# Will this change to a Trainium2 kernel pass its check?

The kernel runs 3 model parts in a row (wan, longf, mobilellm) on the 8 cores of one Trainium2 chip. It is written with Tile and Bass and kept as a source tree under src/, which a build step joins into one file. The check builds it, runs it in the instruction-level simulator with the race detector on, and compares the outputs with a reference. The source before the change passes.

## The change

~~~diff
--- a/src/common/exchange.py
+++ b/src/common/exchange.py
@@ -29,7 +29,7 @@
 class Net:
     def __init__(self, tc):
         self.tc, self.nc, self.open, self.shared = tc, tc.nc, {}, {}
-        self.lines, self.turn, self.pairs = 0, 0, [[], []]
+        self.lines, self.turn, self.pairs, self.owed = 0, 0, [[], []], []
     def _peer(self, arm, rank, to, n):
         p = get_cc_xor_peer_info(arm.logical, rank ^ to, node_id_4=arm.node_id_4)
         return dict(pid=p.peer_pid, routing_id=p.peer_routing_id, dma_engine_mask=_mask(p.peer_dma_mask, n))
@@ -70,7 +70,10 @@
             engine.clobber_nop([engine.lower_ap(d if _is_ap(d) else d[:]) for d in t.dsts])
             engine.nop().then_inc(here, 1)
         t.dsts = []
+    def owe(self, name):
+        self.owed.append(name)
     def retire(self, engine, *names):
+        names, self.owed = [*self.owed, *names], []
         ts = [self.open.pop(name) for name in names]
         srcs, gone = [s for t in ts for s in t.srcs], self.local(f"gone_{engine.engine.name}")
         with self.tc.tile_critical(done={(gone, 1): srcs}):
--- a/src/common/softmax.py
+++ b/src/common/softmax.py
@@ -15,12 +15,14 @@
     nc = ctx.nc
     nc.vector.reciprocal(st[:, 3:4], st[:, 2:3])
     nc.vector.tensor_scalar(p, p, st[:, 3:4], None, op0=ALU.mult)
-def flip(ctx, ring, p, blocks, out, copy):
+def transposes(ctx, ring, p, blocks):
     nc, m, n = ctx.nc, p.shape[0], blocks[0][1]
     ps = ctx.banks.take(ring, (128, len(blocks), m), BF16)
     for b, (a, _) in enumerate(blocks):
         nc.tensor.transpose(ps[:n, b, :], p[:, a:a + n], ctx.consts.ident[:m, :m])
-    copy(out, ps[:n, :, :])
+    return ps[:n, :, :]
+def flip(ctx, ring, p, blocks, out, copy):
+    copy(out, transposes(ctx, ring, p, blocks))
 def masked_scores(ctx, ps, q, keys, mask):
     nc, m = ctx.nc, ps.shape[0]
     for k, at, n in keys:
--- a/src/wan/attention.py
+++ b/src/wan/attention.py
@@ -1,13 +1,13 @@
 from src.common.matmul import accumulate
 from src.common.order import pipeline
-from src.common.softmax import divide, exponents, flip
+from src.common.softmax import divide, exponents, transposes
 from src.common.types import F32
 from src.common.vectors import wide
 from src.wan.config import HEADS, T
-S, TR, AV = (4, 6), (3,), (2,)
+S, TR, AV = (4, 6), (2, 3), (1,)
 def attend(ctx, keys, values, mix):
     nc, a, vec = ctx.nc, ctx.arena, ctx.vecs["wan"]
-    q, rq, ps, p, pT, st, out = a["qT"], a["rq"], {}, {}, {}, {}, {}
+    q, rq, ps, p, flipped, pT, st, out = a["qT"], a["rq"], {}, {}, {}, {}, {}, {}
     def scores(u):
         t, i = divmod(u, HEADS)
         ps[u] = ctx.banks.take(S, (128, 1024), F32)
@@ -19,8 +19,10 @@
         exponents(ctx, ps[u][:], p[u][:], st[u], rq[:, t:t + 1])
     def turn(u):
         divide(ctx, p[u][:], st[u])
+        flipped[u] = transposes(ctx, TR, p[u][:], [(128 * b, 128) for b in range(8)])
+    def copy(u):
         pT[u] = a.next("pT")
-        flip(ctx, TR, p[u][:], [(128 * b, 128) for b in range(8)], pT[u][:], nc.vector.tensor_copy if u % 3 == 2 else nc.scalar.copy)
+        (nc.vector.tensor_copy if u % 3 == 2 else nc.scalar.copy)(pT[u][:], flipped[u])
     def sums(u):
         t, i = divmod(u, HEADS)
         g, j = divmod(i, 4)
@@ -32,5 +34,5 @@
         if i in (3, 5):
             g, n = i // 4, i % 4 + 1
             nc.vector.tensor_add(mix[t][:, 4 * g:4 * g + n, :], out[g][:, 0:n, :], wide(vec.col("b_v", 4 * g, n), 128))
-    yield from pipeline(2 * HEADS, (0, scores), (1, weights), (2, turn), (4, keep), (3, sums))
+    yield from pipeline(2 * HEADS, (5, keep), (0, scores), (4, sums), (1, weights), (2, turn), (3, copy))
 
--- a/src/wan/layer.py
+++ b/src/wan/layer.py
@@ -26,8 +26,6 @@
     for t in range(2):
         ln1.residual(ctx, t, res[t])
         yield
-    start.source_products(ctx)
-    yield
 def keys(ctx, fetch_more):
     a, nc, vec = ctx.arena, ctx.nc, ctx.vecs["early"]
     sq, sums = a.next("sq"), []
@@ -40,10 +38,8 @@
     t = proj.post_key_sums(ctx, "kstat", sq, "kstat", "kstat_in")
     ctx.stream.hold(ctx.net, t)
     ctx.stream.ahead(2)
-    start.memory_rows(ctx)
+    start.more_vectors(ctx)
     start.source_vectors(ctx)
-    ctx.stream.ahead(3)
-    start.more_vectors(ctx)
     fetch_more()
     yield
     rk = a.next("rk")
@@ -71,14 +67,18 @@
     yield
 def source_positions(ctx):
     yield from start.memory(ctx)
+    start.source_products(ctx)
+    yield
     yield from source.project(ctx)
     ctx.source_sent = source.send(ctx)
+    yield
 def before_out(ctx):
     yield from mod.land(ctx, 24, ctx.nc.tensor)
     mod.biases(ctx)
     yield
+def source_norm(ctx):
     yield from source.finish(ctx, ctx.source_sent)
-    ctx.net.retire(ctx.nc.vector, "source")
+    ctx.net.owe("source")
     yield
 def run(ctx, clear_first, fetch_more, prepare, half_done):
     a, net, nc = ctx.arena, ctx.net, ctx.nc
@@ -88,27 +88,27 @@
     k, v, small = keys(ctx, fetch_more), values(ctx, clear_first), after_keys(ctx, res)
     play((k, 1), (small, 1), (k, HEADS + 1), (small, 1), (v, 2), (k, None), (v, None), (small, 1), (queries(ctx), None), (small, None))
     ctx.stream.hold(net, ctx.arrivals[-1])
-    drain(mod.own_part(ctx, ["w_mod_b.0", "w_mod_b.1"]), source_positions(ctx))
     ctx.vecs["wan"].turn(TURN)
     proj.query_scale(ctx, "q", ctx.q_sums, a["qstat"], a["qstat_in"], a["rq"])
-    pieces = before_out(ctx)
+    own, pieces, gate, keep = mod.own_part(ctx, ["w_mod_b.0", "w_mod_b.1"]), source_positions(ctx), before_out(ctx), source_norm(ctx)
     for t in ctx.arrivals[:3]:
         net.land(t, nc.tensor)
     k_tiles = [a["k_own"], *ctx.k_in]
     v_rows = [v[:, t, :] for v in (a["v_own"], *ctx.v_in) for t in range(2)]
     mix, xb, cq, stat, stat_in, rc = ([a.next(n) for _ in range(2)] for n in ("mixT", "x1", "cqT", "cstat", "cstat_in", "rc"))
     look = attention.attend(ctx, k_tiles, v_rows, mix)
-    out = [reduce.attention_out(ctx, t, "w_o", mix[t], xb[t], "in_o", half_res=res[t], scale=2, bias_row=0) for t in range(2)]
+    out = [reduce.attention_out(ctx, t, ((0,), (0, 1))[t], "w_o", mix[t], xb[t], "in_o", half_res=res[t], scale=2, bias_row=0) for t in range(2)]
     query = [cross.queries(ctx, t, xb[t], cq[t], stat[t], stat_in[t]) for t in range(2)]
     play((look, 3))
     for t in ctx.arrivals[3:]:
         net.land(t, nc.tensor)
-    play((look, 1), (pieces, 1), (look, 1), (pieces, 1), (look, 1), (pieces, 1), (look, 3), (pieces, 1), (look, 1), (pieces, None), (out[0], 1), (look, 1), (out[0], 1), (look, 1), (out[0], 1), (look, 1), (out[0], 1), (look, 1),
-         (out[0], 1), (look, 1), (out[0], 1), (look, None), (out[0], 1), (query[0], 1))
+    play((look, 2), (own, 2), (look, 1), (own, None), (pieces, 1), (look, 1), (pieces, 2), (look, 1), (pieces, 2), (look, 1), (pieces, 1), (look, 1),
+         (pieces, 1), (look, 1), (gate, None), (pieces, 1), (look, 1), (pieces, 1), (out[0], 1), (look, 1), (pieces, 1), (out[0], 1), (look, 1), (pieces, None), (out[0], 1), (look, 1),
+         (out[0], 1), (look, 1), (keep, 1), (out[0], 1), (look, None), (keep, 1), (out[0], 1), (keep, None), (out[0], 1), (query[0], 1))
     net.retire(nc.tensor, "k_near", "k_far", "k_hop", "v_near", "v_far", "v_hop")
     mix2, xb2 = [a.next("mixT") for _ in range(2)], [a.next("x2") for _ in range(2)]
     seek = [cross.attend(ctx, t, cq[t], stat[t], stat_in[t], rc[t], mix2[t]) for t in range(2)]
-    out2 = [reduce.attention_out(ctx, t, "w_co", mix2[t], xb2[t], "in_co", res=xb[t], bias_row=2) for t in range(2)]
+    out2 = [reduce.attention_out(ctx, t, (0, 1), "w_co", mix2[t], xb2[t], "in_co", res=xb[t], bias_row=2) for t in range(2)]
     h2 = [a.next("h2T") for _ in range(2)]
     norm = [ffn.norm(ctx, xb2[t], h2[t]) for t in range(2)]
     play((query[0], 1), (out[1], 1), (query[0], 2), (out[1], 1), (query[0], 1), (out[1], 1), (seek[0], 1), (out[1], 1), (seek[0], 3),
--- a/src/wan/mod.py
+++ b/src/wan/mod.py
@@ -41,7 +41,7 @@
     nc.vector.tensor_add(a["mods"][:, at:at + RANKS * n], ps[:], ctx.vecs["b_mod"].col("b_mod", at, RANKS * n))
     i = 0 if at == 0 else 1
     nc.vector.tensor_scalar(a["mod_plus"][:, i, :], mod(ctx, 3 * i + 1, 0, KT), 1.0, None, op0=ALU.add)
-    ctx.net.retire(nc.vector, f"mod{n}")
+    ctx.net.owe(f"mod{n}")
     yield
 def biases(ctx):
     nc, a, vec = ctx.nc, ctx.arena, ctx.vecs["wan"]
--- a/src/wan/plan.py
+++ b/src/wan/plan.py
@@ -11,17 +11,17 @@
         Buf("b_vrows", (72, 128), BF16, s, s), Buf("b_vcols", (128, 72), F32, s, "w_att"),
         Buf("e_vrows", (24, 128), BF16, s, "w_mod"), Buf("e_vcols", (128, 24), F32, s, "w_q"),
         Buf("w_vrows", (96, 128), BF16, s, "w_mem"), Buf("w_vcols", (128, 96), F32, s, "w_down"),
-        Buf("s_vrows", (8, 128), BF16, s, "w_mem"), Buf("s_vcols", (128, 8), F32, s, "w_mem"),
-        Buf("bg", (128, 12), F32, s, "w_q"), Buf("gg", (128, 2), F32, s, "w_mem"), Buf("bg_source", (128, 2), F32, s, "w_mem"),
+        Buf("s_vrows", (8, 128), BF16, s, "w_att"), Buf("s_vcols", (128, 8), F32, s, "w_att"),
+        Buf("bg", (128, 12), F32, s, "w_q"), Buf("gg", (128, 2), F32, s, "w_att"), Buf("bg_source", (128, 2), F32, s, "w_att"),
         Buf("mod_own", (128, 6), F32, s, "w_att", copies=2), Buf("mod_rows", (6, 128), F32, s, "w_att", copies=2),
         Buf("mods_rows", (48, 128), F32, s, "w_att", copies=2), Buf("mods", (128, 72), F32, s, "w_down"),
         Buf("mod_plus", (128, 2, KT), F32, s, "w_up"), Buf("mod_bias", (128, 3, KT), F32, s, "w_down"),
         *(Buf(f"x_rows{t}", (128, 1536), BF16, s, "w_q") for t in range(2)), Buf("hello", (1, 8), F32, s, "m_out", copies=2), Buf("n_rows", (128, 2, 1536), BF16, s, "w_mod"),
         Buf("bn", (128, 2, 3, 6), F32, s, s), Buf("mv", (128, 2, 2), F32, s, s),
         Buf("nT", (128, 2, KT, 128), BF16, s, "w_mod"),
-        Buf("mem_rows", (128, 2, 1536), BF16, s, "w_mem"), Buf("memT", (128, KT, MEM), BF16, "w_q", "w_mem"),
+        Buf("memT", (128, KT, MEM), BF16, "w_att", "w_att"),
         Buf("ck_part", (128, 2, MEM), BF16, "w_mem", "w_att"), Buf("cv_part", (128, 2, 192), BF16, "w_mem", "w_att"),
-        Buf("ck_sq", (128, 2, MEM), BF16, "w_mem", "w_mem"), Buf("ck_sum", (1, MEM), F32, "w_mem", "w_att"), Buf("ck_sums", (8, MEM), F32, s, "w_att"),
+        Buf("ck_sq", (128, 2, MEM), BF16, "w_att", "w_att"), Buf("ck_sum", (1, MEM), F32, "w_mem", "w_att"), Buf("ck_sums", (8, MEM), F32, s, "w_att"),
         Buf("x0h", (128, KT, 128), BF16, s, "w_cross", copies=2), Buf("x2h", (128, 2, KT, 128), BF16, "w_up", "l_in"),
         Buf("hT", (128, 2, KT, 128), BF16, "w_mod", "w_q"),
         Buf("cs_rows", (128, 2, 2, 64), BF16, s, "w_kv"), Buf("cs_twice", (128, 2, 2, 128), BF16, s, "w_kv"),
@@ -44,7 +44,7 @@
         Buf("in_o", (128, 4, 128), BF16, "w_q", "w_cross", copies=6),
         Buf("in_co", (128, 4, 128), BF16, "w_att", "w_up", copies=6),
         Buf("in_down", (128, 4, 128), BF16, "w_ln2", "l_qkv", copies=6),
-        Buf("cqT", (128, 6, 128), BF16, "w_att", "w_ln2", copies=2), Buf("csq", (128, 6, 128), BF16, "w_att", "w_cross", copies=1),
+        Buf("cqT", (128, 6, 128), BF16, "w_cross", "w_ln2", copies=2), Buf("csq", (128, 6, 128), BF16, "w_cross", "w_cross", copies=1),
         Buf("cstat", (128, 1), F32, s, "w_down", copies=2), Buf("cstat_in", (128, 1), F32, s, "w_down", copies=2),
         Buf("rc", (128, 1), F32, s, "w_down", copies=2),
         Buf("mean", (128, 128), F32, "w_ln2", "w_up", copies=2), Buf("rstd", (128, 128), F32, "w_ln2", "w_up", copies=2),
@@ -64,6 +64,7 @@
     for c in range(2):
         at = bass.ds(rank * 768 + 3072 + 384 * c, 384)
         out.append(Load(f"w_mod_b.{c}", ((0, 128, (12, 384)), None, tall(ins["wan_w_mod"], at))))
+    out.append(Load("w_mem", ((0, 128, (2, 1536)), None, ins["wan_mem"].rearrange("(t p) d -> p t d", p=128))))
     out.append(Load("w_ckv", ((0, 128, (12, 192)), None, tall(ins["wan_w_ck"], slice(0, 192))),
                     ((12 * 192, 128, (12, 192)), None, tall(ins["wan_w_cv"], slice(0, 192)))))
     for w in ("w_o", "w_cq", "w_co"):
--- a/src/wan/proj.py
+++ b/src/wan/proj.py
@@ -41,7 +41,7 @@
     nc, a = ctx.nc, ctx.arena
     ctx.net.land(t, nc.vector)
     nc.vector.tensor_add(out[:], a[stat][:], a[stat_in][:])
-    ctx.net.retire(nc.vector, name)
+    ctx.net.owe(name)
     rsqrt(ctx, out[:], out[:], D, EPS)
 def row_sums(ctx, ring, name, sq, stat, stat_in, tokens):
     nc = ctx.nc
@@ -54,7 +54,7 @@
     nc = ctx.nc
     ctx.net.land(t, nc.vector)
     nc.vector.tensor_add(out[:], stat[:], stat_in[:])
-    ctx.net.retire(nc.vector, name)
+    ctx.net.owe(name)
     rsqrt(ctx, out[:], out[:], D, EPS, factor=SCALE)
 def values(ctx, weight, src, out):
     nc = ctx.nc
--- a/src/wan/reduce.py
+++ b/src/wan/reduce.py
@@ -2,11 +2,10 @@
 from src.common.residual import share_and_add
 from src.common.types import ACT, F32
 from src.wan.mod import mod
-ACC = (0, 1)
-def attention_out(ctx, t, weight, mix, xb, recv, half_res=None, res=None, scale=None, bias_row=0):
+def attention_out(ctx, t, ring, weight, mix, xb, recv, half_res=None, res=None, scale=None, bias_row=0):
     nc, bias = ctx.nc, ctx.arena["mod_bias"]
     def product(c):
-        ps = ctx.banks.take(ACC, (128, 4, 128), F32)
+        ps = ctx.banks.take(ring, (128, 4, 128), F32)
         for j in range(4):
             m = 4 * c + j
             w, at = ctx.stream.get(f"{weight}.{m // 6}", shape=(6, 768)), 128 * (m % 6)
--- a/src/wan/source.py
+++ b/src/wan/source.py
@@ -3,7 +3,7 @@
 from src.common.norms import rsqrt
 from src.common.types import ACT, F32
 from src.wan.config import D, EPS, KT, MEM
-ACC = (0, 1, 2, 3)
+ACC = (0,)
 COLS = 192
 def project(ctx):
     nc, a, vec = ctx.nc, ctx.arena, ctx.vecs["source"]
@@ -18,6 +18,7 @@
     ps = ctx.banks.take(ACC, (1, MEM), F32)
     accumulate(nc, ps[:], [(ctx.consts.ones[:n, 0:1], sq[:n, j, :]) for j, n in enumerate((128, 64))])
     nc.vector.tensor_copy(a["ck_sum"][:], ps[:])
+    yield
     for t in range(2):
         ps = ctx.banks.take(ACC, (128, COLS), F32)
         accumulate(nc, ps[:], [(mem[:, k, 128 * t:128 * t + 128], wv[:, k, :]) for k in range(KT)])
@@ -41,7 +42,7 @@
 def finish(ctx, sent):
     nc, a = ctx.nc, ctx.arena
     ctx.net.land(sent, nc.vector)
-    ps = ctx.banks.take((3,), (128, MEM), F32)
+    ps = ctx.banks.take(ACC, (128, MEM), F32)
     nc.tensor.matmul(ps[:], ctx.consts.exact_ones[:RANKS, :], a["ck_sums"][:], start=True, stop=True)
     rk = a.next("rk")
     rsqrt(ctx, rk[:], ps[:], D, EPS)
--- a/src/wan/start.py
+++ b/src/wan/start.py
@@ -2,11 +2,11 @@
 from src.common.transpose import rows_to_cols
 from src.common.vectors import Vectors
 from src.wan.config import KT
-RING = (4, 5, 6, 7)
+RING, BESIDE = (4, 5, 6, 7), (0,)
 def tokens(ctx):
     for t in range(2):
         x = ctx.arena[f"x_rows{t}"]
-        fetch(ctx, ctx.nc.sync, f"x{t}", [(x[:], ctx.ins["wan_x"][128 * t:128 * t + 128, :])], [x])
+        fetch(ctx, ctx.nc.scalar, f"x{t}", [(x[:], ctx.ins["wan_x"][128 * t:128 * t + 128, :])], [x])
 def inputs(ctx):
     nc, a, ins = ctx.nc, ctx.arena, ctx.ins
     fetch(ctx, nc.scalar, "cond", [(a["cond_rows"][:], ins["wan_cond"].rearrange("o (t p) -> (o t) p", p=128))], [a["cond_rows"]])
@@ -26,7 +26,7 @@
     ctx.nc.vector.tensor_mul(ctx.arena["bg"][:, 0:12], v.col("b_q", 0, 12), v.col("g_qn", 0, 12))
 def source_products(ctx):
     nc, a, v = ctx.nc, ctx.arena, ctx.vecs["source"]
-    v.turn(RING)
+    v.turn(BESIDE)
     nc.vector.tensor_mul(a["gg"][:], v.col("g_ckn", 0, 2), v.col("g_cqn", 0, 2))
     nc.vector.tensor_mul(a["bg_source"][:], v.col("b_ck", 0, 2), a["gg"][:])
 def rotary(ctx):
@@ -39,13 +39,11 @@
         out = a[("cosT", "sinT")[i]]
         for t in range(2):
             rows_to_cols(ctx, RING, twice[:, i, t, :], 1, lambda k0, n, ps: nc.vector.tensor_copy(out[:, 128 * t:128 * t + 128], ps[:, 0, :]))
-def memory_rows(ctx):
-    rows = ctx.arena["mem_rows"]
-    fetch(ctx, ctx.nc.sync, "mem", [(rows[:], ctx.ins["wan_mem"].rearrange("(t p) d -> p t d", p=128))], [rows])
 def memory(ctx):
-    nc, a = ctx.nc, ctx.arena
+    nc, rows = ctx.nc, ctx.stream.get("w_mem", shape=(2, 1536))
     for t in range(2):
-        cols = a["memT"][:, :, 128 * t:128 * t + 128]
-        rows_to_cols(ctx, RING, a["mem_rows"][:, t], KT, lambda k0, n, ps: nc.scalar.copy(cols[:, k0:k0 + n, :], ps[:, :, :]), 6)
-        yield
+        for part in range(2):
+            cols = ctx.arena["memT"][:, 6 * part:6 * part + 6, 128 * t:128 * t + 128]
+            rows_to_cols(ctx, BESIDE, rows[:, t, 768 * part:768 * part + 768], 6, lambda k0, n, ps: nc.scalar.copy(cols, ps[:, :, :]), 6)
+            yield
 
~~~

## Review

The diff moves several calls of retire in src/wan/layer.py, src/wan/mod.py and src/wan/proj.py to a new list, owed, that the next retire on any engine empties. This read, from that hunk, is to find out: which semaphore does retire count, who waits on it, and what frees the tiles of an exchange?

~~~text
$ cat -n src/common/exchange.py | sed -n '25,104p'
25	    srcs: list
26	def _mask(full, n):
27	    bits = [b for b in range(16) if full >> b & 1][:n]
28	    return sum(1 << b for b in bits)
29	class Net:
30	    def __init__(self, tc):
31	        self.tc, self.nc, self.open, self.shared = tc, tc.nc, {}, {}
32	        self.lines, self.turn, self.pairs = 0, 0, [[], []]
33	    def _peer(self, arm, rank, to, n):
34	        p = get_cc_xor_peer_info(arm.logical, rank ^ to, node_id_4=arm.node_id_4)
35	        return dict(pid=p.peer_pid, routing_id=p.peer_routing_id, dma_engine_mask=_mask(p.peer_dma_mask, n))
36	    def local(self, name):
37	        if name not in self.shared:
38	            self.shared[name] = self.tc.alloc_semaphore("net_" + name)
39	        return self.shared[name]
40	    def line(self, name):
41	        self.lines += 1
42	        return Line(*(self.tc.alloc_semaphore(f"{name}{self.lines}_{end}", fresh=True) for end in ("recv", "sent")))
43	    def post(self, name, table, dsts, srcs, after=None, line=None):
44	        nc = self.nc
45	        sends = {r: table(r) for r in range(RANKS)}
46	        arrive = {r: sum(s.count(q) for q in sends for s in sends[q] if s.to == r) for r in range(RANKS)}
47	        leave = {r: sum(s.count(r) for s in sends[r]) for r in range(RANKS)}
48	        line = line or self.line(name)
49	        all_in, all_out = max(arrive.values()), max(leave.values())
50	        line.arrived, line.left = line.arrived + all_in, line.left + all_out
51	        t = Transfer(line, line.arrived, line.left, dsts, srcs)
52	        posted = self.local("posted")
53	        with self.tc.tile_critical(done={(posted, 1): srcs + dsts}):
54	            if after is not None:
55	                nc.gpsimd.wait_ge(after.line.recv, after.arrive)
56	            for arm in nc.gpsimd.switch_core_id(n=N_ARMS):
57	                r = arm.logical % RANKS
58	                for s in sends[r]:
59	                    nc.gpsimd.remote_dma(s.out, s.src, remote_sem=line.recv, local_sem=line.sent, **self._peer(arm, r, s.to, s.count(r)))
60	                for sem, short in ((line.recv, all_in - arrive[r]), (line.sent, all_out - leave[r])):
61	                    if short:
62	                        nc.gpsimd.sem_inc(sem, short)
63	            nc.gpsimd.nop().then_inc(posted, 1)
64	        self.open[name] = t
65	        return t
66	    def land(self, t, engine):
67	        here = self.local(f"here_{engine.engine.name}")
68	        with self.tc.tile_critical(done={(here, 1): t.dsts}):
69	            engine.wait_ge(t.line.recv, t.arrive)
70	            engine.clobber_nop([engine.lower_ap(d if _is_ap(d) else d[:]) for d in t.dsts])
71	            engine.nop().then_inc(here, 1)
72	        t.dsts = []
73	    def retire(self, engine, *names):
74	        ts = [self.open.pop(name) for name in names]
75	        srcs, gone = [s for t in ts for s in t.srcs], self.local(f"gone_{engine.engine.name}")
76	        with self.tc.tile_critical(done={(gone, 1): srcs}):
77	            for t in ts:
78	                engine.wait_ge(t.line.sent, t.leave)
79	            engine.clobber_nop([engine.lower_ap(s if _is_ap(s) else s[:]) for s in srcs])
80	            engine.nop().then_inc(gone, 1)
81	    def clear(self, tiles):
82	        cleared = self.local("cleared")
83	        with self.tc.tile_critical(done={(cleared, 1): tiles}):
84	            for t in tiles:
85	                last = self.nc.gpsimd.memset(t[:], 0.0)
86	            last.then_inc(cleared, 1)
87	            self.nc.gpsimd.wait_ge(cleared, 1)
88	    def hello(self, arena):
89	        dst, src = arena.next("hello"), arena.next("hello")
90	        self.nc.gpsimd.memset(src[:], 0.0)
91	        return self.swap("hello", dst, src)
92	    def swap(self, name, dst, src, line=None):
93	        return self.post(name, lambda r: [Send(r ^ 1, dst[:], src[:])], [dst], [src], line=line)
94	    def pair_lines(self, n):
95	        mine = self.pairs[self.turn]
96	        self.turn = 1 - self.turn
97	        while len(mine) < n:
98	            mine.append(self.line("pair"))
99	        return mine[:n]
100	    def gather(self, name, near, far, hop, src):
101	        far_t = self.post(name + "_far", lambda r: [Send(r ^ 4, far[:], src[:])], [far], [src])
102	        near_t = self.post(name + "_near", lambda r: [Send(r ^ 2, near[:], src[:])], [near], [src])
103	        return name, far, hop, near_t, far_t
104	    def forward(self, gathered):
~~~

The lines show that retire waits on each transfer's sent count and then frees its source tiles; pair_lines reuses lines in two alternating sets. From those names, this grep is to find out: where does each retire, pair_lines, swap, post and land stand, and on which engine?

~~~text
$ grep -rnE 'retire\(|pair_lines|\.swap\(|\.post\(|\.land\(|share_and_add|stat_swap|line=' src
src/wan/proj.py:39:    return ctx.net.swap(name, a[stat_in], a[stat])
src/wan/proj.py:42:    ctx.net.land(t, nc.vector)
src/wan/proj.py:44:    ctx.net.retire(nc.vector, name)
src/wan/proj.py:52:    return ctx.net.swap(name, stat_in, stat)
src/wan/proj.py:55:    ctx.net.land(t, nc.vector)
src/wan/proj.py:57:    ctx.net.retire(nc.vector, name)
src/wan/reduce.py:2:from src.common.residual import share_and_add
src/wan/reduce.py:25:    yield from share_and_add(ctx, f"{weight}{t}", "part", recv, 3, product, finish, add)
src/wan/cross.py:35:    ctx.sums[t] = ctx.net.swap(f"cq{t}", stat_in, stat)
src/wan/output.py:19:    return ctx.net.post("y0", table, [hold[:, :]], [src])
src/wan/layer.py:21:    drain(mod.land(ctx, 0, ctx.nc.tensor))
src/wan/layer.py:77:    yield from mod.land(ctx, 24, ctx.nc.tensor)
src/wan/layer.py:81:    ctx.net.retire(ctx.nc.vector, "source")
src/wan/layer.py:96:        net.land(t, nc.tensor)
src/wan/layer.py:105:        net.land(t, nc.tensor)
src/wan/layer.py:108:    net.retire(nc.tensor, "k_near", "k_far", "k_hop", "v_near", "v_far", "v_hop")
src/wan/source.py:40:    return ctx.net.post("source", table, [ck, cv, sums], [a["ck_part"], a["cv_part"], a["ck_sum"]])
src/wan/source.py:43:    ctx.net.land(sent, nc.vector)
src/wan/mod.py:33:    ctx.mod_sent = n, dst, ctx.net.post(f"mod{n}", lambda r: [Send(q, dst[n * r:n * r + n, :], rows[0:n], 8) for q in range(RANKS)], [dst], [rows])
src/wan/mod.py:37:    ctx.net.land(t, engine)
src/wan/mod.py:44:    ctx.net.retire(nc.vector, f"mod{n}")
src/wan/ffn.py:4:from src.common.residual import share_and_add
src/wan/ffn.py:76:    yield from share_and_add(ctx, "w_down", "part", "in_down", 6, product, finish, add, lag=1)
src/mobilellm/handover.py:15:    return ctx.net.post("m_in", table, [dst], [blocks])
src/mobilellm/handover.py:19:    ctx.net.land(sent, nc.scalar)
src/mobilellm/handover.py:44:    return ctx.net.post("m_rows", table, [dst], [src])
src/mobilellm/layer.py:25:    ctx.m_rows_sent.append(ctx.net.post(f"y2{c}", table, [hold], [y]))
src/mobilellm/layer.py:31:    ctx.m_share_sent = ctx.net.post("y2share", table, [both], [share])
src/mobilellm/layer.py:34:    ctx.net.land(ctx.m_share_sent, nc.vector)
src/mobilellm/layer.py:37:        ctx.net.land(t, ctx.nc.sync)
src/mobilellm/layer.py:44:    net.land(ctx.m_sent, nc.tensor)
src/mobilellm/layer.py:45:    net.retire(nc.tensor, "m_in", "m_rows")
src/mobilellm/layer.py:47:    net.retire(nc.tensor, "m_kv")
src/mobilellm/layer.py:48:    net.land(rows_sent, nc.vector)
src/mobilellm/sublayer.py:3:from src.common.residual import share_and_add
src/mobilellm/sublayer.py:27:    yield from share_and_add(ctx, "m_o", "m_part", "m_in_o", 3, product, finish, add)
src/mobilellm/sublayer.py:89:    both = share_and_add(ctx, "m_down", "m_part", "m_in_d", 2, product, finish, add, lag=1)
src/mobilellm/qkv.py:46:    ctx.m_sent = ctx.net.post("m_kv", table, list(ctx.m_kv_in), [kv])
src/schedule.py:48:                ctx.net.land(t, nc.sync)
src/schedule.py:52:    ctx.net.retire(nc.sync, *list(ctx.net.open))
(65 lines in all)
~~~

Lines of src/wan, src/mobilellm and src/schedule.py came out, 65 lines in all, cut before src/common. src/wan/reduce.py:25 enters share_and_add from src/common/residual.py, and the change alters the ring of product. The read is to find out: which sent-count waits and retires does share_and_add make?

~~~text
$ cat -n src/common/residual.py | sed -n '1,60p'
1	def share_and_add(ctx, name, part_buf, recv_buf, chunks, product, finish, add, lag=3):
2	    net, lines, sent, late = ctx.net, ctx.net.pair_lines(chunks), [], None
3	    def send(c, ps):
4	        part, recv = ctx.arena.next(part_buf), ctx.arena.next(recv_buf)
5	        finish(c, part, ps)
6	        sent.append((part, recv, net.swap(f"{name}.{c}", recv, part, lines[c])))
7	    def join(c):
8	        part, recv, t = sent[c]
9	        net.land(t, ctx.nc.vector)
10	        add(c, part, recv)
11	    for c in range(chunks + 1 + lag):
12	        ps = product(c) if c < chunks else None
13	        if late is not None:
14	            send(c - 1, late)
15	        late = ps
16	        if c > lag:
17	            join(c - lag - 1)
18	        if c == chunks + lag:
19	            net.retire(ctx.nc.vector, *(f"{name}.{i}" for i in range(chunks)))
20	        yield
~~~

The diff moves memT, ck_sq, cqT, csq and s_vrows to other stages and drops mem_rows. The next read, from the Buf hunks in src/wan/plan.py, is to find out: which stages follow which, and which streamed loads stand where in the list of loads beside the new w_mem?

~~~text
$ cat -n src/wan/plan.py | sed -n '1,80p'
1	from concourse import bass
2	from src.common.arena import Buf
3	from src.common.stream import Load, tall
4	from src.common.types import BF16, F32
5	from src.wan.config import FF_OWN, KT, MEM, T, UP_TILES
6	STAGES = ["w_start", "w_mod", "w_kv", "w_q", "w_mem", "w_att", "w_cross", "w_ln2", "w_up", "w_down", "w_out"]
7	def bufs():
8	    s = "w_start"
9	    return [
10	        Buf("cond_rows", (12, 128), BF16, s, s), Buf("condT", (128, 12), BF16, s, "w_att"),
11	        Buf("b_vrows", (72, 128), BF16, s, s), Buf("b_vcols", (128, 72), F32, s, "w_att"),
12	        Buf("e_vrows", (24, 128), BF16, s, "w_mod"), Buf("e_vcols", (128, 24), F32, s, "w_q"),
13	        Buf("w_vrows", (96, 128), BF16, s, "w_mem"), Buf("w_vcols", (128, 96), F32, s, "w_down"),
14	        Buf("s_vrows", (8, 128), BF16, s, "w_mem"), Buf("s_vcols", (128, 8), F32, s, "w_mem"),
15	        Buf("bg", (128, 12), F32, s, "w_q"), Buf("gg", (128, 2), F32, s, "w_mem"), Buf("bg_source", (128, 2), F32, s, "w_mem"),
16	        Buf("mod_own", (128, 6), F32, s, "w_att", copies=2), Buf("mod_rows", (6, 128), F32, s, "w_att", copies=2),
17	        Buf("mods_rows", (48, 128), F32, s, "w_att", copies=2), Buf("mods", (128, 72), F32, s, "w_down"),
18	        Buf("mod_plus", (128, 2, KT), F32, s, "w_up"), Buf("mod_bias", (128, 3, KT), F32, s, "w_down"),
19	        *(Buf(f"x_rows{t}", (128, 1536), BF16, s, "w_q") for t in range(2)), Buf("hello", (1, 8), F32, s, "m_out", copies=2), Buf("n_rows", (128, 2, 1536), BF16, s, "w_mod"),
20	        Buf("bn", (128, 2, 3, 6), F32, s, s), Buf("mv", (128, 2, 2), F32, s, s),
21	        Buf("nT", (128, 2, KT, 128), BF16, s, "w_mod"),
22	        Buf("mem_rows", (128, 2, 1536), BF16, s, "w_mem"), Buf("memT", (128, KT, MEM), BF16, "w_q", "w_mem"),
23	        Buf("ck_part", (128, 2, MEM), BF16, "w_mem", "w_att"), Buf("cv_part", (128, 2, 192), BF16, "w_mem", "w_att"),
24	        Buf("ck_sq", (128, 2, MEM), BF16, "w_mem", "w_mem"), Buf("ck_sum", (1, MEM), F32, "w_mem", "w_att"), Buf("ck_sums", (8, MEM), F32, s, "w_att"),
25	        Buf("x0h", (128, KT, 128), BF16, s, "w_cross", copies=2), Buf("x2h", (128, 2, KT, 128), BF16, "w_up", "l_in"),
26	        Buf("hT", (128, 2, KT, 128), BF16, "w_mod", "w_q"),
27	        Buf("cs_rows", (128, 2, 2, 64), BF16, s, "w_kv"), Buf("cs_twice", (128, 2, 2, 128), BF16, s, "w_kv"),
28	        Buf("cosT", (128, T), F32, s, "w_q"), Buf("sinT", (128, T), F32, s, "w_q"),
29	        Buf("xg", (128, 2, T), BF16, "w_kv", "w_q", copies=3), Buf("sq", (128, 6, T), BF16, "w_kv", "w_q"),
30	        Buf("t1", (128, 2, T), F32, "w_kv", "w_q", copies=2), Buf("t3", (128, 2, T), F32, "w_kv", "w_kv", copies=3),
31	        Buf("kstat", (128, T), F32, "w_kv", "w_q"), Buf("kstat_in", (128, T), F32, s, "w_kv"),
32	        Buf("rk", (128, T), F32, "w_kv", "w_att", copies=2),
33	        Buf("qstat", (128, 2), F32, s, "w_down"), Buf("qstat_in", (128, 2), F32, s, "w_down"), Buf("rq", (128, 2), F32, s, "w_down"),
34	        Buf("ck", (128, 6, MEM), BF16, s, "w_ln2"), Buf("cv", (128, 2, 768), BF16, s, "w_ln2"),
35	        Buf("k_own", (128, 6, T), BF16, "w_kv", "w_att"), Buf("k_in", (128, 6, T), BF16, s, "w_att", copies=3),
36	        Buf("v_own", (128, 2, 768), BF16, "w_kv", "w_att"), Buf("v_in", (128, 2, 768), BF16, s, "w_att", copies=3),
37	        Buf("qT", (128, 6, T), BF16, "w_q", "w_att"),
38	        Buf("p", (128, 1024), BF16, "w_att", "w_ln2", copies=3),
39	        Buf("pT", (128, 8, 128), BF16, "w_att", "w_ln2", copies=2),
40	        Buf("st", (128, 8), F32, s, "w_down", copies=6),
41	        Buf("mixT", (128, 6, 128), BF16, "w_att", "w_up", copies=2),
42	        Buf("x1", (128, KT, 128), BF16, "w_att", "w_ln2", copies=2), Buf("x2", (128, KT, 128), BF16, "w_cross", "w_up", copies=2),
43	        Buf("part", (128, 4, 128), BF16, "w_att", "l_qkv", copies=6),
44	        Buf("in_o", (128, 4, 128), BF16, "w_q", "w_cross", copies=6),
45	        Buf("in_co", (128, 4, 128), BF16, "w_att", "w_up", copies=6),
46	        Buf("in_down", (128, 4, 128), BF16, "w_ln2", "l_qkv", copies=6),
47	        Buf("cqT", (128, 6, 128), BF16, "w_att", "w_ln2", copies=2), Buf("csq", (128, 6, 128), BF16, "w_att", "w_cross", copies=1),
48	        Buf("cstat", (128, 1), F32, s, "w_down", copies=2), Buf("cstat_in", (128, 1), F32, s, "w_down", copies=2),
49	        Buf("rc", (128, 1), F32, s, "w_down", copies=2),
50	        Buf("mean", (128, 128), F32, "w_ln2", "w_up", copies=2), Buf("rstd", (128, 128), F32, "w_ln2", "w_up", copies=2),
51	        Buf("sq2", (128, KT, 128), BF16, "w_ln2", "w_up"),
52	        Buf("h2T", (128, KT, 128), BF16, "w_ln2", "w_up", copies=2),
53	        Buf("hid", (128, UP_TILES, T), BF16, "w_up", "w_down"),
54	        Buf("x3T", (128, KT, T), BF16, "w_down", "l_qkv"), Buf("x3b", (128, 8, 6, 32), BF16, "w_down", "l_att"),
55	        Buf("y_rows", (128, 2, 1536), BF16, "w_out", "m_out"),
56	    ]
57	def loads(ins, rank):
58	    out = [Load("w_mod_a", ((0, 128, (12, 384)), None, tall(ins["wan_w_mod"], bass.ds(rank * 384, 384))))]
59	    def tall12(w, c, n=384):
60	        out.append(Load(f"{w}.{c}", ((0, 128, (12, n)), None, tall(ins["wan_" + w], slice(384 * c, 384 * c + n)))))
61	    for w in ("w_k", "w_v", "w_q"):
62	        for c in range(2):
63	            tall12(w, c)
64	    for c in range(2):
65	        at = bass.ds(rank * 768 + 3072 + 384 * c, 384)
66	        out.append(Load(f"w_mod_b.{c}", ((0, 128, (12, 384)), None, tall(ins["wan_w_mod"], at))))
67	    out.append(Load("w_ckv", ((0, 128, (12, 192)), None, tall(ins["wan_w_ck"], slice(0, 192))),
68	                    ((12 * 192, 128, (12, 192)), None, tall(ins["wan_w_cv"], slice(0, 192)))))
69	    for w in ("w_o", "w_cq", "w_co"):
70	        for c in range(2):
71	            if w == "w_cq":
72	                tall12(w, c)
73	            else:
74	                out.append(Load(f"{w}.{c}", ((0, 128, (6, 768)), None, tall(ins["wan_" + w], slice(768 * c, 768 * c + 768)))))
75	    for c in range(6):
76	        tall12("w_up", c, min(384, FF_OWN - 384 * c))
77	    down = ins["wan_w_down"]
78	    for c in range(6):
79	        cols = slice(256 * c, 256 * c + 256)
80	        out.append(Load(f"w_down.{c}", ((0, 128, (17, 256)), None, tall(down[0:17 * 128, :], cols)),
~~~

Residual lines 11-19 close nothing wrongly yet: each retire there runs after the last join. Plan lines 22-24 and 47 show tiles that change stage, so bytes can move. From the Buf imports, this read is to find out: how does the arena place tiles and what waits when one tile follows another on the same bytes?

~~~text
$ cat -n src/common/arena.py | sed -n '1,80p'
1	from dataclasses import dataclass
2	from concourse import mybir
3	BANK = 2048
4	LIMIT = 212_800
5	@dataclass(frozen=True)
6	class Buf:
7	    name: str
8	    shape: tuple
9	    dtype: object
10	    first: str
11	    last: str
12	    copies: int = 1
13	    @property
14	    def slot_bytes(self):
15	        n = 1
16	        for d in self.shape[1:]:
17	            n *= d
18	        return -(-n * mybir.dt.size(self.dtype) // 32) * 32
19	    @property
20	    def bytes(self):
21	        return self.slot_bytes * self.copies
22	def place(bufs, stages):
23	    at = {s: i for i, s in enumerate(stages)}
24	    span = {b.name: (at[b.first], at[b.last]) for b in bufs}
25	    long = lambda b: 1 + span[b.name][1] - span[b.name][0]
26	    for key in (lambda b: -b.bytes * long(b), lambda b: -b.bytes * long(b) ** 2, lambda b: -b.bytes * long(b) ** 0.5,
27	                lambda b: (-long(b), -b.bytes), lambda b: -b.bytes, lambda b: (span[b.name][0], -b.bytes)):
28	        placed, lost = _lowest(sorted(bufs, key=key), span)
29	        if not lost:
30	            return placed
31	    raise AssertionError(f"SBUF plan: no room for {lost}")
32	def _lowest(bufs, span):
33	    placed = {}
34	    for b in bufs:
35	        lo, hi = span[b.name]
36	        assert lo <= hi, b.name
37	        taken = sorted((placed[o.name], placed[o.name] + o.bytes) for o in bufs
38	                       if o.name in placed and span[o.name][0] <= hi and lo <= span[o.name][1])
39	        off = 0
40	        for a, z in taken:
41	            if off + b.bytes <= a:
42	                break
43	            off = max(off, z)
44	        if off + b.bytes > LIMIT:
45	            return placed, b.name
46	        placed[b.name] = off
47	    return placed, None
48	class Arena:
49	    def __init__(self, pool, bufs, stages):
50	        self.pool, self.bufs = pool, {b.name: b for b in bufs}
51	        assert len(self.bufs) == len(bufs), "two buffers of one name"
52	        self.offsets, self.made, self.turn = place(bufs, stages), {}, {}
53	    def __getitem__(self, name):
54	        if name not in self.made:
55	            self.made[name] = self.next(name)
56	        return self.made[name]
57	    def next(self, name):
58	        b = self.bufs[name]
59	        turn = self.turn[name] = self.turn.get(name, -1) + 1
60	        off = self.offsets[name] + b.slot_bytes * (turn % b.copies)
61	        return self.pool.tile(list(b.shape), b.dtype, name=f"{name}_{turn}", offset=off)
62	class Banks:
63	    def __init__(self, pool):
64	        self.pool, self.turn, self.count = pool, {}, 0
65	    def take(self, ring, shape, dtype):
66	        turn = self.turn[ring] = self.turn.get(ring, -1) + 1
67	        self.count += 1
68	        bank = ring[turn % len(ring)]
69	        return self.pool.tile(list(shape), dtype, name=f"ps{self.count}", offset=bank * BANK)
~~~

Arena lines 65-69 give a ring of one bank the same bank at each take, and src/common/residual.py:12-14 takes product(c) before send(c-1) reads the earlier tile. The diff gives out[0] ring (0,). From pool.tile with an offset, this grep is to find out: where does Tile order an overlapping new tile against the old one's readers?

~~~text
$ grep -rnE 'def tile\(|def release|def _release|overlap|deadlock|Deadlock|released|def alloc_tile' lib/concourse
(library or docs, not printed)
~~~

That grep pointed to lib/concourse/tile_scheduler.py:119-146, where a scheduling frame with something parked for good calls a hook and, unless the hook itself raises, raises DeadlockException, whose text gives the slot waits if there are any. It did not show what parks a tile. This grep in docs/ is to find out: which page says when an offset tile is released and what the next tile waits for?

~~~text
$ grep -rnE 'offset=|[Rr]elease.*(slot|tile|last|pool)|slot_wait|(old|earlier|previous) tile' docs
(library or docs, not printed)
~~~

Besides the bank 0 hazard, retires lost, tile bytes moved and new queue orders remain open. The grep pointed to docs/trainium-docs/programming-models/02-tile.md:48 for the release rule of tiles with offsets. This read is to find out: when an old tile is used after a later overlapping one is written, does Tile deadlock or run on?

~~~text
$ cat -n docs/trainium-docs/programming-models/02-tile.md | sed -n '44,70p'
(library or docs, not printed)
~~~

Page line 48 says that for tiles placed with offset= the first write of a new tile is held until earlier-written tiles on the same bytes were last used. Two entries of pieces stand between the first three steps of out[0] in the diff, and out[0] has ring (0,). This read is to find out: what does each piece of source.project put in bank 0, and which engine reads it?

~~~text
$ cat -n src/wan/source.py | sed -n '1,56p'
1	from src.common.exchange import RANKS, Send
2	from src.common.matmul import accumulate
3	from src.common.norms import rsqrt
4	from src.common.types import ACT, F32
5	from src.wan.config import D, EPS, KT, MEM
6	ACC = (0, 1, 2, 3)
7	COLS = 192
8	def project(ctx):
9	    nc, a, vec = ctx.nc, ctx.arena, ctx.vecs["source"]
10	    mem, ck, cv, sq = a["memT"], a["ck_part"], a["cv_part"], a["ck_sq"]
11	    wk, wv = ctx.stream.get("w_ckv", shape=(12, COLS)), ctx.stream.get("w_ckv", 12 * COLS, shape=(12, COLS))
12	    for j, n in enumerate((128, 64)):
13	        ps = ctx.banks.take(ACC, (128, MEM), F32)
14	        accumulate(nc, ps[:n], [(wk[:, k, 128 * j:128 * j + n], mem[:, k, :]) for k in range(KT)])
15	        nc.scalar.activation(ck[:n, j, :], ps[:n], ACT.Identity, bias=a["bg_source"][:n, j:j + 1], scale=a["gg"][:n, j:j + 1])
16	        nc.scalar.activation(sq[:n, j, :], ps[:n], ACT.Square, bias=vec.col("b_ck", j)[:n])
17	        yield
18	    ps = ctx.banks.take(ACC, (1, MEM), F32)
19	    accumulate(nc, ps[:], [(ctx.consts.ones[:n, 0:1], sq[:n, j, :]) for j, n in enumerate((128, 64))])
20	    nc.vector.tensor_copy(a["ck_sum"][:], ps[:])
21	    for t in range(2):
22	        ps = ctx.banks.take(ACC, (128, COLS), F32)
23	        accumulate(nc, ps[:], [(mem[:, k, 128 * t:128 * t + 128], wv[:, k, :]) for k in range(KT)])
24	        nc.scalar.copy(cv[:, t, :], ps[:])
25	        yield
26	def send(ctx):
27	    a = ctx.arena
28	    ck, cv, sums = a["ck"], a["cv"], a["ck_sums"]
29	    def table(r):
30	        side, block = divmod(r, 4)
31	        out = [Send(q, sums[r:r + 1, :], a["ck_sum"][:], 1) for q in range(RANKS)]
32	        for g in range(4):
33	            to = 2 * g + side
34	            for j in range(3):
35	                head, half = divmod(3 * block + j, 2)
36	                rows = slice(64 * (j % 2), 64 * (j % 2) + 64)
37	                out.append(Send(to, ck[64 * half:64 * half + 64, head, :], a["ck_part"][rows, j // 2, :], 4))
38	            out += [Send(to, cv[:, t, COLS * block:COLS * block + COLS], a["cv_part"][:, t, :], 8) for t in range(2)]
39	        return out
40	    return ctx.net.post("source", table, [ck, cv, sums], [a["ck_part"], a["cv_part"], a["ck_sum"]])
41	def finish(ctx, sent):
42	    nc, a = ctx.nc, ctx.arena
43	    ctx.net.land(sent, nc.vector)
44	    ps = ctx.banks.take((3,), (128, MEM), F32)
45	    nc.tensor.matmul(ps[:], ctx.consts.exact_ones[:RANKS, :], a["ck_sums"][:], start=True, stop=True)
46	    rk = a.next("rk")
47	    rsqrt(ctx, rk[:], ps[:], D, EPS)
48	    yield
49	    for j in range(3):
50	        rows = a["ck"][:, 2 * j:2 * j + 2, :]
51	        nc.vector.tensor_mul(rows, rows, rk[:].unsqueeze(1).broadcast_to([128, 2, MEM]))
52	        yield
~~~

In src/wan/layer.py the diff passes ring (0,) to out[0], while ps of chunk 0 stays unread until the next step. The other side of the bank 0 hazard is the finish handed to share_and_add. This read is to find out: on which engine does finish read the held ps, and does it touch another bank?

~~~text
$ cat -n src/wan/reduce.py | sed -n '1,26p'
1	from src.common.matmul import accumulate
2	from src.common.residual import share_and_add
3	from src.common.types import ACT, F32
4	from src.wan.mod import mod
5	ACC = (0, 1)
6	def attention_out(ctx, t, weight, mix, xb, recv, half_res=None, res=None, scale=None, bias_row=0):
7	    nc, bias = ctx.nc, ctx.arena["mod_bias"]
8	    def product(c):
9	        ps = ctx.banks.take(ACC, (128, 4, 128), F32)
10	        for j in range(4):
11	            m = 4 * c + j
12	            w, at = ctx.stream.get(f"{weight}.{m // 6}", shape=(6, 768)), 128 * (m % 6)
13	            accumulate(nc, ps[:, j, :], [(w[:, i, at:at + 128], mix[:, i, :]) for i in range(6)]
14	                       + ([(ctx.consts.half[:], res[:, m, :])] if res is not None else []))
15	        return ps
16	    def finish(c, part, ps):
17	        for j in range(4):
18	            m = 4 * c + j
19	            nc.scalar.activation(part[:, j, :], ps[:, j, :], ACT.Identity, bias=bias[:, bias_row, m:m + 1],
20	                                 scale=1.0 if scale is None else mod(ctx, scale, m))
21	        if half_res is not None:
22	            nc.vector.tensor_add(part[:], part[:], half_res[:, 4 * c:4 * c + 4, :])
23	    def add(c, part, got):
24	        nc.vector.tensor_add(xb[:, 4 * c:4 * c + 4, :], part[:], got[:])
25	    yield from share_and_add(ctx, f"{weight}{t}", "part", recv, 3, product, finish, add)
~~~

Source line 24 reads ps on nc.scalar, and reduce line 19 reads the held ps on nc.scalar. By the diff's play list, one piece stands between the first two steps of out[0]. From those lines, this grep is to find out: does the kernel fix Tile's program order, and how does play count steps?

~~~text
$ grep -rnE 'manual_schedule|TileContext\(|schedul|def play|next\(g|def drain|def pipeline|priority|tile_pool|psum_pool|reuse_waits' src
src/main.py:3:from src import schedule
src/main.py:10:    with tc.tile_pool(name="arena", bufs=1) as sbuf, tc.tile_pool(name="banks", bufs=1, space=bass.MemoryType.PSUM) as psum:
src/main.py:11:        schedule.run(tc, ins, outs, sbuf, psum)
src/schedule.py:31:    with tc.manual_schedule():
src/common/order.py:1:def drain(*stages):
src/common/order.py:8:def play(*steps):
src/common/order.py:14:def pipeline(n, *steps):
~~~

src/schedule.py:31 wraps the run in tc.manual_schedule, and play stands at src/common/order.py:8, whose step counting those lines did not show and stays likely. From line 31, this grep is to find out: under manual_schedule, does each engine keep program order, and what happens when an instruction waits for a later one on its own engine?

~~~text
$ grep -rnE 'manual_schedule|program order|Deadlock detected' docs/trainium-docs/programming-models/02-tile.md
(library or docs, not printed)
~~~

The page's line 184 says that inside a manual_schedule region without engines= each engine keeps written order; line 206, that the compile stops if a needed pool slot can be freed only by an instruction written later on the same engine. Lines 24 and 19 both read bank 0 on nc.scalar. Stream slots, moved bytes and the steps of play were not read and stay open. The question now is whether the check ends in that deadlock.

## Verdict

1. The change puts source.project on bank 0 (ACC = (0,)), gives out[0] ring (0,), and plays source pieces between steps of out[0]. Before, source_positions was drained ahead of attention, and out[0] had banks (0, 1).
2. src/common/residual.py:11-15 keeps product(c) unread until the next step sends it. After the first step of out[0], chunk 0 therefore sits in bank 0 (src/common/arena.py:65-69).
3. Taking play's number as steps (likely; its body was not read): memory yields 4 times, source_products once, project 5 times. The counts before out[0] are 1+2+2+1+1+1+1 = 9. The tenth piece, between the first two steps of out[0], is the second cv tile, at t = 1 (src/wan/source.py:21-25).
4. Its matmul into bank 0 must wait for the last read of chunk 0: finish, on nc.scalar (src/wan/reduce.py:19), written in the next step. Its own reader, nc.scalar.copy (src/wan/source.py:24), is written before that finish.
5. src/schedule.py:31 fixes written order. The scalar copy waits for the matmul, the matmul for finish, and finish stands behind the copy: a cycle. 02-tile.md:206 asks for a written order that can run, and names the deadlock for a slot freed only later on the same engine; that this cycle over two engines stops the build too is likely.
6. product(1) before send(0) alone would only stall: the tensor engine waits for nc.scalar. The source norm comes after the fourth step of out[0], when send(2) has read bank 0.
7. Owed retires are emptied by residual.py:19. Moved SBUF bytes, stream slots and queue order stay open, and weigh less than the cycle.

Forecast: deadlock.

## The check

~~~text
tile_stack_wan_longf_mobilellm.py: 49 modules, 1967 lines
E   concourse.bass_interp.DeadlockException: Deadlock detected!
E   Tile ps83_6148 (needed by I-6149, InstMatmult from src/common/matmul.py:4) is waiting for a slot of tag 'offset=0 bytes=2048 bufs=1 align_bytes=32' of pool 'banks' (bufs=1); all of that tag's slots are held by ps81_6092.
E   If the tiles on a line above must be live at the same time, raise bufs= for their tag or give some of them another tag.
E   If tiles on the same bytes must be live at the same time, give one of them other bytes, for example with offset= or a larger ring window.
Core 0 deadlocked waiting for tile slot ps83_6148 (space=PSUM, bytes=262144, tag=Some("offset=0 bytes=2048 bufs=1 align_bytes=32_banks_98")) in I-6149
(cores stuck: [0]; every core's waits and its program are in check.log)
1 failed
~~~

## Finding the cause

The run answered with a build deadlock: ps83, a matmul's tile, waits for a slot of bank 0 that ps81 holds. From those names, this grep in check.log is to find out: which lines of src/ issued the instructions of ps81 and ps83, and which instruction would release ps81?

~~~text
$ grep -rnE 'ps8[0-5]_|I-6149|I-6092' check.log
2:Core 0, ins I-6150, InstMatmult from src/common/matmul.py:4 deadlocked waiting for instruction I-6149, InstMatmult from src/common/matmul.py:4 to start in instruction I-6150
14:Core 0, ins I-6163, InstMatmult from src/common/matmul.py:4 deadlocked waiting for instruction I-6149, InstMatmult from src/common/matmul.py:4 to start in instruction I-6163
17:Core 0, ins I-6164, InstMatmult from src/common/matmul.py:4 deadlocked waiting for instruction I-6149, InstMatmult from src/common/matmul.py:4 to start in instruction I-6164
19:Core 0, ins I-6165, InstMatmult from src/common/matmul.py:4 deadlocked waiting for instruction I-6149, InstMatmult from src/common/matmul.py:4 to start in instruction I-6165
21:Core 0, ins I-6166, InstMatmult from src/common/matmul.py:4 deadlocked waiting for instruction I-6149, InstMatmult from src/common/matmul.py:4 to start in instruction I-6166
23:Core 0, ins I-6167, InstMatmult from src/common/matmul.py:4 deadlocked waiting for instruction I-6149, InstMatmult from src/common/matmul.py:4 to start in instruction I-6167
25:Core 0, ins I-6168, InstMatmult from src/common/matmul.py:4 deadlocked waiting for instruction I-6149, InstMatmult from src/common/matmul.py:4 to start in instruction I-6168
27:Core 0, ins I-6169, InstMatmult from src/common/matmul.py:4 deadlocked waiting for instruction I-6149, InstMatmult from src/common/matmul.py:4 to start in instruction I-6169
28:Core 0, ins I-6170, InstMatmult from src/common/matmul.py:4 deadlocked waiting for instruction I-6149, InstMatmult from src/common/matmul.py:4 to start in instruction I-6170
31:Core 0, ins I-6171, InstMatmult from src/common/matmul.py:4 deadlocked waiting for instruction I-6149, InstMatmult from src/common/matmul.py:4 to start in instruction I-6171
34:Core 0, ins I-6172, InstMatmult from src/common/matmul.py:4 deadlocked waiting for instruction I-6149, InstMatmult from src/common/matmul.py:4 to start in instruction I-6172
37:Core 0, ins I-6173, InstMatmult from src/common/matmul.py:4 deadlocked waiting for instruction I-6149, InstMatmult from src/common/matmul.py:4 to start in instruction I-6173
40:Core 0, ins I-6174, InstMatmult from src/common/matmul.py:4 deadlocked waiting for instruction I-6149, InstMatmult from src/common/matmul.py:4 to start in instruction I-6174
45:Core 0, ins I-6180, InstMatmult from src/common/matmul.py:4 deadlocked waiting for instruction I-6149, InstMatmult from src/common/matmul.py:4 to start in instruction I-6180
49:Core 0, ins I-6181, InstMatmult from src/common/matmul.py:4 deadlocked waiting for instruction I-6149, InstMatmult from src/common/matmul.py:4 to start in instruction I-6181
53:Core 0, ins I-6182, InstMatmult from src/common/matmul.py:4 deadlocked waiting for instruction I-6149, InstMatmult from src/common/matmul.py:4 to start in instruction I-6182
[cut]
~~~

The printed lines name I-6149 as a matmul of src/common/matmul.py:4; which lines made ps81 they do not show. From banks.take in the diff, this grep is to find out: which rings of banks stand in src/wan?

~~~text
$ grep -rnE 'banks\.take|^[A-Z, ]+ = \(|rows_to_cols\(|\.turn\(' src/wan
src/wan/proj.py:5:ACC, TURN = (0, 1, 2, 3), (4, 5, 6, 7)
src/wan/proj.py:11:        ps = ctx.banks.take(ACC, (128, T), F32)
src/wan/proj.py:29:    ps = ctx.banks.take(TURN, (128, 2, T), F32)
src/wan/proj.py:36:    ps = ctx.banks.take(ACC, (128, T), F32)
src/wan/proj.py:48:    ps = ctx.banks.take(ring, (128, len(tokens)), F32)
src/wan/proj.py:64:            ps = ctx.banks.take(ACC, (128, 384), F32)
src/wan/reduce.py:8:        ps = ctx.banks.take(ring, (128, 4, 128), F32)
src/wan/cross.py:9:S, TR, AV, ACC = (4, 5, 6, 7), (3,), (2,), (0, 1)
src/wan/cross.py:14:        ps[g] = ctx.banks.take(ACC, (128, n, 128), F32)
src/wan/cross.py:31:    ps = ctx.banks.take(ACC, (128, 1), F32)
src/wan/cross.py:41:        ps[u], st[u] = ctx.banks.take(S, (128, 2, 256), F32), a.next("st")
src/wan/cross.py:66:            out[g] = ctx.banks.take(AV, (128, 4, 128), F32)
src/wan/output.py:8:            ps = ctx.banks.take((4, 5, 6, 7), (128, 6, 128), BF16)
src/wan/layer.py:91:    ctx.vecs["wan"].turn(TURN)
src/wan/start.py:5:RING, BESIDE = (4, 5, 6, 7), (0,)
src/wan/start.py:25:    v.turn(RING)
src/wan/start.py:29:    v.turn(BESIDE)
src/wan/start.py:41:            rows_to_cols(ctx, RING, twice[:, i, t, :], 1, lambda k0, n, ps: nc.vector.tensor_copy(out[:, 128 * t:128 * t + 128], ps[:, 0, :]))
src/wan/start.py:47:            rows_to_cols(ctx, BESIDE, rows[:, t, 768 * part:768 * part + 768], 6, lambda k0, n, ps: nc.scalar.copy(cols, ps[:, :, :]), 6)
src/wan/source.py:6:ACC = (0,)
src/wan/source.py:13:        ps = ctx.banks.take(ACC, (128, MEM), F32)
src/wan/source.py:18:    ps = ctx.banks.take(ACC, (1, MEM), F32)
src/wan/source.py:23:        ps = ctx.banks.take(ACC, (128, COLS), F32)
src/wan/source.py:45:    ps = ctx.banks.take(ACC, (128, MEM), F32)
src/wan/mod.py:6:RING = (4, 5, 6, 7)
src/wan/mod.py:9:    ps = ctx.banks.take(RING, (128, 12), BF16)
src/wan/mod.py:12:    ctx.vecs["b_mod"].turn(RING)
src/wan/mod.py:19:    cond, ps, own, rows = a["condT"], ctx.banks.take((0,), (128, n), F32), a.next("mod_own"), a.next("mod_rows")
src/wan/mod.py:28:    ps = ctx.banks.take((0,), (n, 128), F32)
src/wan/mod.py:38:    ps = ctx.banks.take((0,), (128, RANKS * n), F32)
src/wan/attention.py:7:S, TR, AV = (4, 6), (2, 3), (1,)
src/wan/attention.py:13:        ps[u] = ctx.banks.take(S, (128, 1024), F32)
src/wan/attention.py:30:            out[g] = ctx.banks.take(AV, (128, 4, 128), F32)
src/wan/ffn.py:9:ACC, UP = (0, 1, 2, 3, 4, 5, 6, 7), (4, 5, 6, 7, 0, 1, 2)
src/wan/ffn.py:13:    ps = ctx.banks.take((3,), (128, 128), F32)
src/wan/ffn.py:22:    ps = ctx.banks.take((3,), (128, 128), F32)
src/wan/ffn.py:43:            at, size, bank = 128 * (m % 3), min(128, FF_OWN - 128 * m), ctx.banks.take(UP, (128, 128), F32)
src/wan/ffn.py:58:        ps = ctx.banks.take(ACC, (128, 2, T), F32)
src/wan/ln1.py:6:RING = (4, 5, 6, 7)
src/wan/ln1.py:14:    rows_to_cols(ctx, RING, n[:, t], KT, lambda k0, m, ps: (nc.scalar.copy if k0 else nc.vector.tensor_copy)(nT[:, t, k0:k0 + m, :], ps[:, :, :]), 6)
(41 lines in all)
~~~

The bank rings of src/wan are still to be weighed against the play list. From the diff hunk in src/wan/layer.py, this read is to find out: in what order do pieces, look, own, gate, out[0] and keep now stand, and which of their steps lie between the first and fourth steps of out[0]?

~~~text
$ cat -n src/wan/layer.py | sed -n '64,124p'
64	                          lambda i: vec.col("b_q", i), sq, done)
65	    ctx.q_sums = proj.row_sums(ctx, TURN, "q", sq, a["qstat"], a["qstat_in"], [slice(0, 128), slice(128, 256)])
66	    ctx.arrivals = [*ctx.net.forward(ctx.k_sent), *ctx.net.forward(ctx.v_sent)]
67	    yield
68	def source_positions(ctx):
69	    yield from start.memory(ctx)
70	    start.source_products(ctx)
71	    yield
72	    yield from source.project(ctx)
73	    ctx.source_sent = source.send(ctx)
74	    yield
75	def before_out(ctx):
76	    yield from mod.land(ctx, 24, ctx.nc.tensor)
77	    mod.biases(ctx)
78	    yield
79	def source_norm(ctx):
80	    yield from source.finish(ctx, ctx.source_sent)
81	    ctx.net.owe("source")
82	    yield
83	def run(ctx, clear_first, fetch_more, prepare, half_done):
84	    a, net, nc = ctx.arena, ctx.net, ctx.nc
85	    ctx.k_in, ctx.v_in, ctx.sums = [a.next("k_in") for _ in range(3)], [a.next("v_in") for _ in range(3)], {}
86	    res = [a.next("x0h") for _ in range(2)]
87	    begin(ctx)
88	    k, v, small = keys(ctx, fetch_more), values(ctx, clear_first), after_keys(ctx, res)
89	    play((k, 1), (small, 1), (k, HEADS + 1), (small, 1), (v, 2), (k, None), (v, None), (small, 1), (queries(ctx), None), (small, None))
90	    ctx.stream.hold(net, ctx.arrivals[-1])
91	    ctx.vecs["wan"].turn(TURN)
92	    proj.query_scale(ctx, "q", ctx.q_sums, a["qstat"], a["qstat_in"], a["rq"])
93	    own, pieces, gate, keep = mod.own_part(ctx, ["w_mod_b.0", "w_mod_b.1"]), source_positions(ctx), before_out(ctx), source_norm(ctx)
94	    for t in ctx.arrivals[:3]:
95	        net.land(t, nc.tensor)
96	    k_tiles = [a["k_own"], *ctx.k_in]
97	    v_rows = [v[:, t, :] for v in (a["v_own"], *ctx.v_in) for t in range(2)]
98	    mix, xb, cq, stat, stat_in, rc = ([a.next(n) for _ in range(2)] for n in ("mixT", "x1", "cqT", "cstat", "cstat_in", "rc"))
99	    look = attention.attend(ctx, k_tiles, v_rows, mix)
100	    out = [reduce.attention_out(ctx, t, ((0,), (0, 1))[t], "w_o", mix[t], xb[t], "in_o", half_res=res[t], scale=2, bias_row=0) for t in range(2)]
101	    query = [cross.queries(ctx, t, xb[t], cq[t], stat[t], stat_in[t]) for t in range(2)]
102	    play((look, 3))
103	    for t in ctx.arrivals[3:]:
104	        net.land(t, nc.tensor)
105	    play((look, 2), (own, 2), (look, 1), (own, None), (pieces, 1), (look, 1), (pieces, 2), (look, 1), (pieces, 2), (look, 1), (pieces, 1), (look, 1),
106	         (pieces, 1), (look, 1), (gate, None), (pieces, 1), (look, 1), (pieces, 1), (out[0], 1), (look, 1), (pieces, 1), (out[0], 1), (look, 1), (pieces, None), (out[0], 1), (look, 1),
107	         (out[0], 1), (look, 1), (keep, 1), (out[0], 1), (look, None), (keep, 1), (out[0], 1), (keep, None), (out[0], 1), (query[0], 1))
108	    net.retire(nc.tensor, "k_near", "k_far", "k_hop", "v_near", "v_far", "v_hop")
109	    mix2, xb2 = [a.next("mixT") for _ in range(2)], [a.next("x2") for _ in range(2)]
110	    seek = [cross.attend(ctx, t, cq[t], stat[t], stat_in[t], rc[t], mix2[t]) for t in range(2)]
111	    out2 = [reduce.attention_out(ctx, t, (0, 1), "w_co", mix2[t], xb2[t], "in_co", res=xb[t], bias_row=2) for t in range(2)]
112	    h2 = [a.next("h2T") for _ in range(2)]
113	    norm = [ffn.norm(ctx, xb2[t], h2[t]) for t in range(2)]
114	    play((query[0], 1), (out[1], 1), (query[0], 2), (out[1], 1), (query[0], 1), (out[1], 1), (seek[0], 1), (out[1], 1), (seek[0], 3),
115	         (out[1], 1), (seek[0], 1), (out[1], 1), (seek[0], 1), (out[1], 1), (query[1], 1), (seek[0], 1), (query[1], 2), (seek[0], None),
116	         (out2[0], 1), (query[1], 1), (out2[0], 1), (query[1], 1), (out2[0], 1), (seek[1], 1), (out2[0], 1),
117	         (seek[1], 3), (out2[0], 1), (seek[1], 1), (out2[0], 1), (seek[1], 1), (out2[0], 1), (norm[0], 1), (seek[1], 1), (norm[0], 1),
118	         (seek[1], None), (out2[1], 1), (norm[0], 2), (out2[1], 1), (norm[0], 1), (out2[1], 1), (norm[0], 1), (out2[1], 1),
119	         (norm[0], 1))
120	    up = [ffn.up(ctx, t, h2[t]) for t in range(2)]
121	    play((up[0], 1), (out2[1], 2), (up[0], 1), (out2[1], 1), (norm[1], 1), (up[0], 1), (norm[1], 3),
122	         (up[0], 1), (norm[1], None), (up[0], None), (up[1], 1), (ffn.halve(ctx, 0, xb2[0]), None), (prepare, 1),
123	         (up[1], 1), (ffn.halve(ctx, 1, xb2[1]), None), (prepare, None), (up[1], None))
124	    down = ffn.down(ctx, half_done)
~~~

The play list gives the order but not the meaning of its numbers. From src/common/order.py:8, which the earlier grep listed as play, this read is to find out: does each number count yields of a generator, and does pipeline run its functions in the listed order within one step?

~~~text
$ cat -n src/common/order.py | sed -n '1,30p'
1	def drain(*stages):
2	    for s in stages:
3	        for _ in s:
4	            pass
5	def chain(*stages):
6	    for s in stages:
7	        yield from s
8	def play(*steps):
9	    for stage, n in steps:
10	        if n is None:
11	            drain(stage)
12	        for _ in range(n or 0):
13	            next(stage, None)
14	def pipeline(n, *steps):
15	    for i in range(n + max(skew for skew, _ in steps)):
16	        for skew, work in steps:
17	            if 0 <= i - skew < n:
18	                work(i - skew)
19	        yield
~~~

play's numbers count yields, and pipeline runs functions in listed order. Between the first and second steps of out[0], line 106 plays the tenth piece; between the second and third it plays the rest. From the first grep of check.log, this one is to find out: which instructions read ps81, and in which order on the scalar engine?

~~~text
$ grep -rnE '(ps81_6092|ps83_6148|ps82_[0-9]+)\)|^Core 0, ins I-6[0-9]+, InstActivation' check.log
95:Core 0, ins I-6194, InstActivation from src/wan/reduce.py:18 deadlocked waiting for instruction I-6161, InstTensorCopy from src/wan/source.py:25 to start in instruction I-6194
96:Core 0, ins I-6195, InstActivation from src/wan/reduce.py:18 deadlocked waiting for instruction I-6194, InstActivation from src/wan/reduce.py:18 to start in instruction I-6195
97:Core 0, ins I-6196, InstActivation from src/wan/reduce.py:18 deadlocked waiting for instruction I-6194, InstActivation from src/wan/reduce.py:18 to start in instruction I-6196
98:Core 0, ins I-6196, InstActivation from src/wan/reduce.py:18 deadlocked waiting for instruction I-6195, InstActivation from src/wan/reduce.py:18 to start in instruction I-6196
99:Core 0, ins I-6197, InstActivation from src/wan/reduce.py:18 deadlocked waiting for instruction I-6194, InstActivation from src/wan/reduce.py:18 to start in instruction I-6197
100:Core 0, ins I-6197, InstActivation from src/wan/reduce.py:18 deadlocked waiting for instruction I-6196, InstActivation from src/wan/reduce.py:18 to start in instruction I-6197
101:Core 0, ins I-6197, InstActivation from src/wan/reduce.py:18 deadlocked waiting for instruction I-6195, InstActivation from src/wan/reduce.py:18 to start in instruction I-6197
~~~

From the diff's piece count, this grep in check.log is to find out: which instructions with src/wan/source.py and src/wan/reduce.py lines are named as waiting, so that the two readers of bank 0 can be told apart?

~~~text
$ grep -rnE '^Core 0, ins I-6[0-9]+, Inst[A-Za-z]+ from src/wan/(source|reduce)|ins I-6[0-9]+, InstActivation from src/wan' check.log
13:Core 0, ins I-6161, InstTensorCopy from src/wan/source.py:25 deadlocked waiting for instruction I-6160, InstMatmult from src/common/matmul.py:4 to complete in instruction I-6161
95:Core 0, ins I-6194, InstActivation from src/wan/reduce.py:18 deadlocked waiting for instruction I-6161, InstTensorCopy from src/wan/source.py:25 to start in instruction I-6194
96:Core 0, ins I-6195, InstActivation from src/wan/reduce.py:18 deadlocked waiting for instruction I-6194, InstActivation from src/wan/reduce.py:18 to start in instruction I-6195
97:Core 0, ins I-6196, InstActivation from src/wan/reduce.py:18 deadlocked waiting for instruction I-6194, InstActivation from src/wan/reduce.py:18 to start in instruction I-6196
98:Core 0, ins I-6196, InstActivation from src/wan/reduce.py:18 deadlocked waiting for instruction I-6195, InstActivation from src/wan/reduce.py:18 to start in instruction I-6196
99:Core 0, ins I-6197, InstActivation from src/wan/reduce.py:18 deadlocked waiting for instruction I-6194, InstActivation from src/wan/reduce.py:18 to start in instruction I-6197
100:Core 0, ins I-6197, InstActivation from src/wan/reduce.py:18 deadlocked waiting for instruction I-6196, InstActivation from src/wan/reduce.py:18 to start in instruction I-6197
101:Core 0, ins I-6197, InstActivation from src/wan/reduce.py:18 deadlocked waiting for instruction I-6195, InstActivation from src/wan/reduce.py:18 to start in instruction I-6197
102:Core 0, ins I-6198, InstTensorTensor from src/wan/reduce.py:21 deadlocked waiting for instruction I-6197, InstActivation from src/wan/reduce.py:18 to complete in instruction I-6198
103:Core 0, ins I-6198, InstTensorTensor from src/wan/reduce.py:21 deadlocked waiting for instruction I-6194, InstActivation from src/wan/reduce.py:18 to complete in instruction I-6198
104:Core 0, ins I-6198, InstTensorTensor from src/wan/reduce.py:21 deadlocked waiting for instruction I-6196, InstActivation from src/wan/reduce.py:18 to complete in instruction I-6198
105:Core 0, ins I-6198, InstTensorTensor from src/wan/reduce.py:21 deadlocked waiting for instruction I-6195, InstActivation from src/wan/reduce.py:18 to complete in instruction I-6198
~~~

check.log lines 95 and 13 answered it: I-6194, the scalar read in reduce.py:18, waits for I-6161, the scalar copy of source.py:25, which waits for matmul I-6160. The patch plays the tenth piece before out[0]'s first step. The question is whether the build then finds an order, and the run agrees with the reference.

The message names ps83, written by I-6149 from w_ckv's product with memT, waiting for bank 0, which ps81 holds. In src/wan/layer.py:105-106 the changed play list runs nine pieces, then the first step of out[0], then the tenth piece, the cv product of source.project for t = 1. share_and_add reads chunk 0 of out[0] one step later (residual.py:12-14), so ps81 is unread when the piece takes bank 0. Under manual_schedule the scalar engine keeps written order: check.log line 95 has I-6194 (reduce.py:18) behind I-6161 (source.py:25), and line 13 has I-6161 behind matmul I-6160 of the same cv tile. The cv matmul waits for the release of ps81, likely by I-6194 to I-6197, which closes the cycle.

~~~diff
--- a/src/wan/layer.py
+++ b/src/wan/layer.py
@@ -103,7 +103,7 @@
     for t in ctx.arrivals[3:]:
         net.land(t, nc.tensor)
     play((look, 2), (own, 2), (look, 1), (own, None), (pieces, 1), (look, 1), (pieces, 2), (look, 1), (pieces, 2), (look, 1), (pieces, 1), (look, 1),
-         (pieces, 1), (look, 1), (gate, None), (pieces, 1), (look, 1), (pieces, 1), (out[0], 1), (look, 1), (pieces, 1), (out[0], 1), (look, 1), (pieces, None), (out[0], 1), (look, 1),
+         (pieces, 1), (look, 1), (gate, None), (pieces, 1), (look, 1), (pieces, 2), (out[0], 1), (look, 1), (out[0], 1), (look, 1), (pieces, None), (out[0], 1), (look, 1),
          (out[0], 1), (look, 1), (keep, 1), (out[0], 1), (look, None), (keep, 1), (out[0], 1), (keep, None), (out[0], 1), (query[0], 1))
     net.retire(nc.tensor, "k_near", "k_far", "k_hop", "v_near", "v_far", "v_hop")
     mix2, xb2 = [a.next("mixT") for _ in range(2)], [a.next("x2") for _ in range(2)]
~~~

The build likely finds an order, since both cv tiles are read before out[0] takes bank 0 and the last piece only posts the source exchange. The run likely passes and matches the reference. The moved SBUF bytes and the stream slots were not read on every side, so a later failure there is possible.

~~~text
tile_stack_wan_longf_mobilellm.py: 49 modules, 1967 lines
Relative error of output 0 in the simulator: 4.532e-03
Relative error of output 1 in the simulator: 6.809e-03
Relative error of output 2 in the simulator: 7.194e-03
1 passed
~~~

## Why

The change gave source.project and out[0] bank 0 alone, and src/wan/layer.py:106 played the cv piece for t = 1 between the first two steps of out[0], while share_and_add (src/common/residual.py:12-14) still held chunk 0 unread. In the failed build matmul I-6149 waits with ps83 for the bank 0 slot that ps81 holds, the scalar copy I-6161 (source.py:25) waits for matmul I-6160, and finish's activation I-6194 (reduce.py:18) waits for I-6161 to start. With ps81 as chunk 0 and ps83 as the cv tile, which the play order implies though no printed line says it, this is a cycle. The patch moved only that piece, ahead of out[0]'s first step, and the check passed.

In these runs the build failed with this piece between chunk 0's product and its finish, and held with the piece before that product.

Read before the verdict: src/common/exchange.py:25-104, src/common/residual.py:1-60, src/wan/plan.py:1-80, src/common/arena.py:1-80, docs/trainium-docs/programming-models/02-tile.md:44-70, src/wan/source.py:1-56, src/wan/reduce.py:1-26.
